# Will this change to a Trainium2 kernel pass its check?

The kernel runs 3 model parts in a row (gptneo, yuan, nllbd) on the 8 cores of one Trainium2 chip. It is written with Tile and Bass and kept as a source tree under src/, which a build step joins into one file. The check builds it, runs it in the instruction-level simulator with the race detector on, and compares the outputs with a reference. The source before the change passes.

## The change

~~~diff
--- a/src/schedule.py
+++ b/src/schedule.py
@@ -49,18 +49,23 @@
             turned.append(keys.turn_chunk(k, c, landed[c], free))
         warm.run(k, WARM_BANK, 48)
         tiles, root = y_norm.run(k)
-        qk, v, projected = project.run(k, tiles, root)
+        q = rope.rotated(k, 0, project.scaled(k, "q", project.product(k, "q", tiles), root))
         turned.append(keys.turn_chunk(k, AHEAD, landed[AHEAD], free))
-        qt, new = rope.run(k, qk)
-        k.pool.wait(projected)
-        memory.clear(k)
+        qt = rope.turned(k, q)
+        key = rope.rotated(k, 2, project.scaled(k, "k", project.product(k, "k", tiles), root))
+        new = rope.new_scores(k, key)
         emptied, kept = [], []
         for c in range(CHUNKS):
             if len(turned) < CHUNKS:
                 turned.append(keys.turn_chunk(k, len(turned), landed[len(turned)], free))
             scored = scores.chunk(k, c, turned[c][0], qt, emptied, kept)
         landed = [y_loads.cache(k, "v", c, (turned[c][1],)) for c in range(CHUNKS)]
-        normed, diag = soften.rows(k, kept[-1], new)
+        s = soften.folded(k, kept[-1])
+        projected = project.product(k, "v", tiles, emptied)
+        normed, diag = soften.rows(k, s, new)
+        v = project.scaled(k, "v", projected, root)
+        k.pool.wait(projected)
+        memory.clear(k)
         weights = soften.columns(k, normed)
         values.begin(k, v, diag)
         for c in range(CHUNKS):
--- a/src/yuan/config.py
+++ b/src/yuan/config.py
@@ -10,7 +10,7 @@
 SCALE = 0.088388348
 KEY_BANKS = (0, 1, 2, 3)
 TURN_BANKS = (6, 7)
-QK_BANK, V_BANK, Q_BANK = 4, 5, 6
+PROJECT_BANKS, Q_BANK = {"q": 4, "k": 6, "v": 5}, 7
 SCORE_BANKS = (4, 5)
 FOLD_BANK, BACK_BANKS = 6, (7, 4)
 MIX_BANKS = (0, 1)
--- a/src/yuan/project.py
+++ b/src/yuan/project.py
@@ -1,18 +1,17 @@
-from src.common.kinds import FN, OP
-from src.yuan.config import QK_BANK, TILES, V_BANK
-def run(k, tiles, root):
-    nc, pe, act, dve = k.nc, k.pe, k.act, k.dve
-    h, w = k.sb("y_h"), [k.sb("y_w" + n) for n in "qkv"]
-    out = [k.bank(QK_BANK)[:, 0:256], k.bank(QK_BANK)[:, 256:512], k.bank(V_BANK)[:, 0:256]]
+from src.common.kinds import FN
+from src.yuan.config import PROJECT_BANKS, TILES
+def product(k, name, tiles, after=()):
+    out = k.bank(PROJECT_BANKS[name])[:, 0:256]
+    k.pe.wait(*after)
     for t in range(TILES):
-        pe.wait(tiles[t])
-        for i in range(3):
-            m = nc.tensor.matmul(out=out[i], lhsT=h[:, t, :], rhs=w[i][:, t, :], start=t == 0 and i != 1, stop=t == TILES - 1, skip_group_check=True)
-    done, r = pe.mark(m), k.sb("y_stat")[:, 2:3]
-    k.ends(done, "y_wq", "y_wk", "y_wv")
-    act.wait(done, root)
-    qk = act.mark(nc.scalar.activation(out=k.sb("y_qk")[:].rearrange("p a b c -> p (a b c)"), in_=k.bank(QK_BANK), func=FN.Copy, scale=r))
-    dve.wait(done, root)
-    v = dve.mark(nc.vector.tensor_scalar(out=k.sb("y_vnew")[:].rearrange("p a b -> p (a b)"), in0=out[2], scalar1=r, scalar2=None, op0=OP.mult))
-    return qk, v, done
+        k.pe.wait(tiles[t])
+        m = k.nc.tensor.matmul(out=out, lhsT=k.sb("y_h")[:, t, :], rhs=k.sb("y_w" + name)[:, t, :], start=t == 0, stop=t == TILES - 1)
+    p = k.pe.mark(m)
+    k.ends(p, "y_w" + name)
+    return p
+def scaled(k, name, ready, root):
+    dest = {"q": k.sb("y_qk")[:, 0:2], "k": k.sb("y_qk")[:, 2:4], "v": k.sb("y_vnew")}[name]
+    dest = dest[:].rearrange("p a b -> p (a b)") if name == "v" else dest.rearrange("p a b c -> p (a b c)")
+    k.act.wait(ready, root)
+    return k.act.mark(k.nc.scalar.activation(out=dest, in_=k.bank(PROJECT_BANKS[name])[:, 0:256], func=FN.Copy, scale=k.sb("y_stat")[:, 2:3]))
 
--- a/src/yuan/rope.py
+++ b/src/yuan/rope.py
@@ -1,24 +1,28 @@
 from src.common import turn
 from src.common.kinds import OP
 from src.yuan.config import Q_BANK, SCALE
-def run(k, ready):
-    nc, dve = k.nc, k.dve
-    qk, t1, t2, rot, stat, angle = (k.sb(n) for n in ("y_qk", "y_t1", "y_t2", "y_rot", "y_stat", "turn"))
-    cos, sin = (angle[:, a:a + 64].unsqueeze(1).unsqueeze(1).broadcast_to([128, 4, 2, 64]) for a in (0, 64))
+def rotated(k, at, ready):
+    nc, dve, heads = k.nc, k.dve, slice(at, at + 2)
+    x, t1, t2, rot, angle = (k.sb(n) for n in ("y_qk", "y_t1", "y_t2", "y_rot", "turn"))
+    cos, sin = (angle[:, a:a + 64].unsqueeze(1).unsqueeze(1).broadcast_to([128, 2, 2, 64]) for a in (0, 64))
     dve.wait(ready)
-    dve.mark(nc.vector.tensor_tensor(out=t1[:], in0=qk[:], in1=cos, op=OP.mult))
-    dve.wait(dve.mark(nc.vector.tensor_tensor(out=t2[:], in0=qk[:], in1=sin, op=OP.mult)))
-    dve.mark(nc.vector.tensor_tensor(out=rot[:, :, 0, :], in0=t1[:, :, 0, :], in1=t2[:, :, 1, :], op=OP.subtract))
-    turned = dve.mark(nc.vector.tensor_tensor(out=rot[:, :, 1, :], in0=t1[:, :, 1, :], in1=t2[:, :, 0, :], op=OP.add))
-    k.pe.wait(turned)
-    q = turn.blocks(k, Q_BANK, [rot[:, i].rearrange("p a b -> p (a b)") for i in range(2)])
-    dve.wait(q)
-    pq = k.half(Q_BANK)[:, 0:256].rearrange("e (h t) -> e h t", h=2)
-    qt = dve.mark(nc.vector.tensor_copy(out=k.sb("y_qt")[:].rearrange("e t h -> e h t"), in_=pq))
+    dve.mark(nc.vector.tensor_tensor(out=t1[:, heads], in0=x[:, heads], in1=cos, op=OP.mult))
+    dve.wait(dve.mark(nc.vector.tensor_tensor(out=t2[:, heads], in0=x[:, heads], in1=sin, op=OP.mult)))
+    dve.mark(nc.vector.tensor_tensor(out=rot[:, heads, 0, :], in0=t1[:, heads, 0, :], in1=t2[:, heads, 1, :], op=OP.subtract))
+    return dve.mark(nc.vector.tensor_tensor(out=rot[:, heads, 1, :], in0=t1[:, heads, 1, :], in1=t2[:, heads, 0, :], op=OP.add))
+def turned(k, ready):
+    rot = k.sb("y_rot")
+    k.pe.wait(ready)
+    k.dve.wait(turn.blocks(k, Q_BANK, [rot[:, i].rearrange("p a b -> p (a b)") for i in range(2)]))
+    source = k.half(Q_BANK)[:, 0:256].rearrange("e (h t) -> e h t", h=2)
+    return k.dve.mark(k.nc.vector.tensor_copy(out=k.sb("y_qt")[:].rearrange("e t h -> e h t"), in_=source))
+def new_scores(k, ready):
+    nc, dve, rot, stat = k.nc, k.dve, k.sb("y_rot"), k.sb("y_stat")
+    dve.wait(ready)
     for i in range(2):
-        new = dve.mark(nc.vector.scalar_tensor_tensor(
-            out=t1[:, 0:1].rearrange("p a b c -> p (a b c)"), in0=rot[:, i].rearrange("p a b -> p (a b)"), scalar=-SCALE,
+        p = dve.mark(nc.vector.scalar_tensor_tensor(
+            out=k.sb("y_t1")[:, 0:1].rearrange("p a b c -> p (a b c)"), in0=rot[:, i].rearrange("p a b -> p (a b)"), scalar=-SCALE,
             in1=rot[:, 2 + i].rearrange("p a b -> p (a b)"), op0=OP.mult, op1=OP.mult, accum_out=stat[:, 4 + i:5 + i]))
-        dve.wait(new)
-    return qt, new
+        dve.wait(p)
+    return p
 
--- a/src/yuan/soften.py
+++ b/src/yuan/soften.py
@@ -1,18 +1,21 @@
-from src.common import turn, warm
+from src.common import turn
 from src.common.kinds import AX, FN, OP
 from src.yuan.config import BACK_BANKS, FOLD_BANK, GROUPS, PACK, RUN, SCALE, SPAN
-def rows(k, kept, new):
-    nc, pe, act, dve = k.nc, k.pe, k.act, k.dve
-    s = k.bank(FOLD_BANK)[:, 0:256].rearrange("p (a h s) -> p a h s", a=RUN, h=2)
+def scores(k):
+    return k.bank(FOLD_BANK)[:, 0:256].rearrange("p (a h s) -> p a h s", a=RUN, h=2)
+def folded(k, kept):
+    s = scores(k)
+    k.pe.wait(kept)
+    for a in range(RUN):
+        for n in ("y_high", "y_low"):
+            m = k.nc.tensor.matmul(out=s[:, a].rearrange("p h s -> p (h s)"), lhsT=k.sb(n)[:, a].rearrange("p n b -> p (n b)"), rhs=k.sb("fold")[:],
+                                   start=a == 0 and n == "y_high", stop=a == RUN - 1 and n == "y_low", skip_group_check=True)
+    return k.pe.mark(m)
+def rows(k, ready, new):
+    nc, act, dve, s = k.nc, k.act, k.dve, scores(k)
     e, pn, dg, stat = k.sb("y_pe"), k.sb("y_pn"), k.sb("y_dg"), k.sb("y_stat")
     fresh, top, low, gap, total = (stat[:, a:a + 2] for a in (4, 6, 8, 10, 12))
-    pe.wait(kept)
-    for a in range(RUN):
-        for n in ("y_high", "y_low"):
-            m = nc.tensor.matmul(out=s[:, a].rearrange("p h s -> p (h s)"), lhsT=k.sb(n)[:, a].rearrange("p n b -> p (n b)"), rhs=k.sb("fold")[:],
-                                 start=a == 0 and n == "y_high", stop=a == RUN - 1 and n == "y_low", skip_group_check=True)
-    dve.wait(pe.mark(m), new)
-    warm.run(k, BACK_BANKS[0], 12)
+    dve.wait(ready, new)
     dve.wait(dve.mark(nc.vector.tensor_reduce(out=top, in_=s.rearrange("p a h s -> p h a s"), axis=AX.XY, op=OP.max)))
     p = dve.mark(nc.vector.scalar_tensor_tensor(out=low, in0=top, scalar=-SCALE, in1=fresh, op0=OP.mult, op1=OP.min))
     dve.wait(p)
~~~

## Review

The diff moves the value projection and memory.clear later, splits the rope, and assigns new PSUM banks. What order does the schedule give to the yuan stage, and what stands after it?

~~~text
$ cat -n src/schedule.py | sed -n '1,80p'
1	from src.common import consts, vectors, warm
2	from src.common.exchange import Exchange
3	from src.common.kernel import Kernel
4	from src.gptneo import down, loads as g_loads, norm as g_norm, plan as g_plan, reduce, up
5	from src.gptneo.config import TURN_BANKS
6	from src.nllbd.config import CQ_BANK, UP_BANKS, WARM_BANK
7	from src.nllbd import claim, cross, finish, loads as n_loads, memory, mlp, plan as n_plan, residual, rows, self_in, self_mix
8	from src.yuan import keys, loads as y_loads, norm as y_norm, out, plan as y_plan, project, rope, scores, soften, values
9	from src.yuan.config import AHEAD, CHUNKS, EARLY
10	def shards(cols, rows, vec):
11	    heads = (None, cols[1], None, None)
12	    return {**g_loads.shards(cols, rows, vec), **y_loads.shards(cols, heads), **n_loads.shards(cols, rows, vec)}
13	def run(tc, ins, outs, stack):
14	    k = Kernel(tc, ins, outs, stack)
15	    nc = tc.nc
16	    consts.place(k.arena)
17	    vectors.place(k.arena)
18	    g_plan.place(k.arena)
19	    y_plan.place(k.arena)
20	    n_plan.place(k.arena)
21	    x = Exchange(k, stack, ["parts0", "y0", "mix", "y1", "mixa", "mixc", "parts1", "y2"], 8)
22	    with k.stage("gptneo"):
23	        landed = g_loads.inputs(k)
24	        ups, downs = g_loads.weights(k)
25	        small = vectors.load_early(k)
26	        ident = consts.make(k)
27	        late = vectors.load_late(k)
28	        k.table("exp")
29	        spread = vectors.spread_early(k, small, ident, TURN_BANKS[1])
30	        h = g_norm.run(k, landed, spread, ident)
31	        k.table("gelu")
32	        hid, up_read = up.run(k, h, ups)
33	        key_loads = [y_loads.cache(k, "k", c, (up_read,)) for c in range(AHEAD)]
34	        y_loads.weights(k)
35	        k.table("exp")
36	        vectors.spread_late(k, late, TURN_BANKS[0])
37	        down.run(k, hid, downs)
38	    x.swap_rows(k.arena.peek("parts0")[:], k.arena.peek("g_part")[:])
39	    free, turned = {}, []
40	    with k.stage("yuan_keys"):
41	        landed = key_loads + [y_loads.cache(k, "k", c, ()) for c in range(AHEAD, CHUNKS)]
42	        for c in range(EARLY):
43	            turned.append(keys.turn_chunk(k, c, landed[c], free))
44	    with k.stage("gptneo_sum"):
45	        reduce.run(k)
46	    x.gather_rows(k.arena.peek("y0")[:], k.arena.peek("g_ys")[:])
47	    with k.stage("yuan"):
48	        for c in range(EARLY, AHEAD):
49	            turned.append(keys.turn_chunk(k, c, landed[c], free))
50	        warm.run(k, WARM_BANK, 48)
51	        tiles, root = y_norm.run(k)
52	        qk, v, projected = project.run(k, tiles, root)
53	        turned.append(keys.turn_chunk(k, AHEAD, landed[AHEAD], free))
54	        qt, new = rope.run(k, qk)
55	        k.pool.wait(projected)
56	        memory.clear(k)
57	        emptied, kept = [], []
58	        for c in range(CHUNKS):
59	            if len(turned) < CHUNKS:
60	                turned.append(keys.turn_chunk(k, len(turned), landed[len(turned)], free))
61	            scored = scores.chunk(k, c, turned[c][0], qt, emptied, kept)
62	        landed = [y_loads.cache(k, "v", c, (turned[c][1],)) for c in range(CHUNKS)]
63	        normed, diag = soften.rows(k, kept[-1], new)
64	        weights = soften.columns(k, normed)
65	        values.begin(k, v, diag)
66	        for c in range(CHUNKS):
67	            mixed = values.chunk(k, c, landed[c], weights)
68	            if c % values.HALF == values.HALF - 1:
69	                values.finish(k, c // values.HALF, mixed)
70	        y_loads.out_weights(k, mixed)
71	        n_loads.memory(k, (projected, scored, kept[-1]))
72	        warm.run(k, WARM_BANK, 44)
73	    x.gather(k.arena.peek("mix")[:], k.arena.peek("y_mt")[:].rearrange("e h t -> e (h t)"))
74	    with k.stage("yuan_out"):
75	        claim.run(k)
76	        out.run(k)
77	        memory_turned = memory.turned(k)
78	        residual.begin(k)
79	        memory.projected(k, memory_turned)
80	    x.gather(k.arena.peek("y1")[:], k.arena.peek("y_ys")[:])
~~~

The schedule places the yuan tensors through y_plan. Which offsets does src/yuan/plan.py give to the yuan tensors?

~~~text
$ cat -n src/yuan/plan.py | sed -n '1,17p'
1	from src.common.kinds import BF, F32
2	from src.yuan.config import BLOCKS, CHUNKS, GROUPS, PACK, RUN, SPAN
3	KB = 1024
4	def place(arena):
5	    arena.plan("flow", 0, *((f"y_kv{c}", [128, BLOCKS, 128], BF) for c in range(CHUNKS)))
6	    arena.plan("keys", 0, ("y_kt", [128, CHUNKS * BLOCKS, 128], BF))
7	    arena.plan("keys", 44 * KB, ("y_pn", [128, RUN, PACK, 2, SPAN], BF))
8	    arena.plan("near", 0, *((f"y_w{n}", [128, 16, 256], BF) for n in "qkvo"))
9	    arena.plan("near", 16 * KB, ("y_blk", [128, PACK, 2, RUN, GROUPS], BF))
10	    arena.plan("work", 0, ("y_h", [128, 16, 128], BF), ("y_qk", [128, 4, 2, 64], F32), ("y_t1", [128, 4, 2, 64], F32), ("y_t2", [128, 4, 2, 64], F32),
11	               ("y_rot", [128, 4, 2, 64], BF), ("y_qt", [128, 128, 2], BF), ("y_dg", [128, 2, 128], BF), ("y_pe", [128, RUN, 2, SPAN], F32),
12	               ("y_mt", [128, 2, 128], BF), ("y_vnew", [128, 2, 128], BF), ("y_ys", [128, 256], BF))
13	    arena.plan("work", 0, ("y_high", [128, RUN, GROUPS, PACK], BF), ("y_low", [128, RUN, GROUPS, PACK], BF))
14	    arena.plan("near", 0, ("y_own0", [128, BLOCKS, PACK, 2], F32), ("y_own1", [128, BLOCKS, PACK, 2], F32), ("y_sum", [128, BLOCKS, PACK], F32))
15	    arena.plan("work", 6 * KB, ("y_sq1", [128, 1024], BF), ("y_sq2", [128, 1024], BF))
16	    arena.plan("fixed", 7 * KB - 64, ("y_stat", [128, 16], F32))
17	    arena.plan("mail", 8 * KB, ("mix", [128, 8, 256], BF), ("y1", [128, 8, 256], BF))
~~~

The diff changes the bank names in src/yuan/config.py. What are the remaining constants of that file, such as EARLY, AHEAD and CHUNKS?

~~~text
$ cat -n src/yuan/config.py | sed -n '1,17p'
1	TILES = 16
2	CHUNKS = 8
3	RUN = 8
4	PACK = RUN // 2
5	SPAN = 128 // RUN
6	GROUPS = 128 // PACK
7	PER_CHUNK = GROUPS // CHUNKS
8	BLOCKS = PER_CHUNK * RUN
9	EARLY, AHEAD = 2, 4
10	SCALE = 0.088388348
11	KEY_BANKS = (0, 1, 2, 3)
12	TURN_BANKS = (6, 7)
13	QK_BANK, V_BANK, Q_BANK = 4, 5, 6
14	SCORE_BANKS = (4, 5)
15	FOLD_BANK, BACK_BANKS = 6, (7, 4)
16	MIX_BANKS = (0, 1)
17	OUT_BANK = 2
~~~

The diff hands emptied from scores.chunk to the value projection. What does scores.chunk append to emptied and kept, and which banks does it write?

~~~text
$ cat -n src/yuan/scores.py | sed -n '1,24p'
1	from src.common.kinds import OP
2	from src.yuan.config import BLOCKS, CHUNKS, PACK, PER_CHUNK, RUN, SCORE_BANKS
3	def chunk(k, c, keys, queries, emptied, kept):
4	    nc, dve, pool, kt, qt = k.nc, k.dve, k.pool, k.sb("y_kt"), k.sb("y_qt")
5	    out = k.bank(SCORE_BANKS[c % 2])[:, 0:BLOCKS * RUN].rearrange("p (n q) -> p n q", q=RUN)
6	    k.pe.wait(queries, *keys, *emptied[c - 2:c - 1] if c > 1 else ())
7	    for j in range(BLOCKS):
8	        group = c * PER_CHUNK + j // RUN
9	        m = nc.tensor.matmul(out=out[:, j, :], lhsT=kt[:, c * BLOCKS + j, :], rhs=qt[:, group * PACK:group * PACK + PACK, :].rearrange("e b h -> e (b h)"),
10	                             start=j == 0, stop=j == BLOCKS - 1, skip_group_check=True)
11	    p = k.pe.mark(m)
12	    own = k.sb(f"y_own{c % 2}")
13	    dve.wait(p, *kept[c - 2:c - 1] if c > 1 else ())
14	    mine = k.sb("blocks")[:].unsqueeze(1).broadcast_to([128, BLOCKS, RUN])
15	    emptied.append(dve.mark(nc.vector.tensor_tensor(out=own[:].rearrange("p n b h -> p n (b h)"), in0=out, in1=mine, op=OP.mult)))
16	    lane, engine = (dve, nc.vector) if c == CHUNKS - 1 else (pool, nc.gpsimd)
17	    score = k.sb("y_sum")
18	    lane.wait(emptied[-1], *kept[-1:])
19	    lane.wait(lane.mark(engine.tensor_tensor(out=score[:], in0=own[:, :, :, 0], in1=own[:, :, :, 1], op=OP.add)))
20	    score = score[:].rearrange("p (n a) b -> p n a b", a=RUN)
21	    high, low = (k.sb(n)[:, :, c * PER_CHUNK:c * PER_CHUNK + PER_CHUNK, :].rearrange("p a n b -> p n a b") for n in ("y_high", "y_low"))
22	    lane.wait(lane.mark(engine.tensor_copy(out=high, in_=score)))
23	    kept.append(lane.mark(engine.tensor_tensor(out=low, in0=score, in1=high, op=OP.subtract)))
24	    return p
~~~

The diff splits rows and drops the warm.run call in src/yuan/soften.py. What do rows and columns wait for before the split?

~~~text
$ cat -n src/yuan/soften.py | sed -n '1,48p'
1	from src.common import turn, warm
2	from src.common.kinds import AX, FN, OP
3	from src.yuan.config import BACK_BANKS, FOLD_BANK, GROUPS, PACK, RUN, SCALE, SPAN
4	def rows(k, kept, new):
5	    nc, pe, act, dve = k.nc, k.pe, k.act, k.dve
6	    s = k.bank(FOLD_BANK)[:, 0:256].rearrange("p (a h s) -> p a h s", a=RUN, h=2)
7	    e, pn, dg, stat = k.sb("y_pe"), k.sb("y_pn"), k.sb("y_dg"), k.sb("y_stat")
8	    fresh, top, low, gap, total = (stat[:, a:a + 2] for a in (4, 6, 8, 10, 12))
9	    pe.wait(kept)
10	    for a in range(RUN):
11	        for n in ("y_high", "y_low"):
12	            m = nc.tensor.matmul(out=s[:, a].rearrange("p h s -> p (h s)"), lhsT=k.sb(n)[:, a].rearrange("p n b -> p (n b)"), rhs=k.sb("fold")[:],
13	                                 start=a == 0 and n == "y_high", stop=a == RUN - 1 and n == "y_low", skip_group_check=True)
14	    dve.wait(pe.mark(m), new)
15	    warm.run(k, BACK_BANKS[0], 12)
16	    dve.wait(dve.mark(nc.vector.tensor_reduce(out=top, in_=s.rearrange("p a h s -> p h a s"), axis=AX.XY, op=OP.max)))
17	    p = dve.mark(nc.vector.scalar_tensor_tensor(out=low, in0=top, scalar=-SCALE, in1=fresh, op0=OP.mult, op1=OP.min))
18	    dve.wait(p)
19	    g = dve.mark(nc.vector.tensor_tensor(out=gap, in0=low, in1=fresh, op=OP.subtract))
20	    act.wait(p)
21	    for i in range(2):
22	        act.mark(nc.scalar.activation(out=e[:, :, i, :], in_=s[:, :, i, :], func=FN.Exp, bias=low[:, i:i + 1], scale=SCALE, accum_out=total[:, i:i + 1]))
23	    act.wait(g)
24	    dve.wait(act.mark(nc.scalar.activation(out=gap, in_=gap, func=FN.Exp)))
25	    dve.wait(dve.mark(nc.vector.tensor_tensor(out=total, in0=total, in1=gap, op=OP.add)))
26	    dve.wait(dve.mark(nc.vector.reciprocal(out=total, in_=total)))
27	    for i in range(2):
28	        each = e[:, :, i, :].unsqueeze(2).broadcast_to([128, RUN, PACK, SPAN])
29	        p = dve.mark(nc.vector.tensor_scalar(out=pn[:, :, :, i, :], in0=each, scalar1=total[:, i:i + 1], scalar2=None, op0=OP.mult))
30	    dve.wait(dve.mark(nc.vector.tensor_tensor(out=gap, in0=gap, in1=total, op=OP.mult)))
31	    for i in range(2):
32	        d = dve.mark(nc.vector.tensor_scalar(out=dg[:, i, :], in0=k.sb("ident")[:], scalar1=gap[:, i:i + 1], scalar2=None, op0=OP.mult))
33	    return p, d
34	def columns(k, ready):
35	    nc, dve, pn, blk, half = k.nc, k.dve, k.sb("y_pn"), k.sb("y_blk"), GROUPS // 2
36	    k.pe.wait(ready)
37	    blocks = [pn[:, a].rearrange("p b h s -> p (b h s)") for a in range(RUN)]
38	    points = []
39	    back = [turn.blocks(k, BACK_BANKS[a // 8], blocks[a:a + 8]) for a in range(0, RUN, 8)]
40	    for g in (slice(0, half), slice(half, GROUPS)):
41	        for i in range(2):
42	            for j, p in enumerate(back):
43	                dve.wait(p)
44	                source = k.half(BACK_BANKS[j]).rearrange("p (a n b) -> p b a n", a=8, b=PACK)[:, :, :, g]
45	                own = k.sb("blocks")[:].rearrange("p (b h) -> p b h", h=2)[:, :, i].unsqueeze(2).unsqueeze(3).broadcast_to([128, PACK, 8, half])
46	                done = dve.mark(nc.vector.tensor_tensor(out=blk[:, :, i, 8 * j:8 * j + 8, g], in0=source, in1=own, op=OP.mult))
47	        points.append(done)
48	    return points
~~~

The schedule takes tiles and root from y_norm.run. Which points are these, and which engine marks them?

~~~text
$ cat -n src/yuan/norm.py | sed -n '1,19p'
1	from src.common import norm, turn
2	from src.common.consts import EPS
3	from src.common.vectors import gain
4	from src.common.kinds import FN, OP
5	from src.yuan.config import TILES, TURN_BANKS
6	def run(k):
7	    nc, act, dve = k.nc, k.act, k.dve
8	    x, h, stat = k.sb("y0"), k.sb("y_h"), k.sb("y_stat")
9	    low = turn.blocks(k, TURN_BANKS[0], [x[:, t::TILES] for t in range(8)])
10	    high = turn.blocks(k, TURN_BANKS[1], [x[:, t::TILES] for t in range(8, 16)])
11	    a = act.mark(nc.scalar.activation(out=k.sb("y_sq1")[:], in_=x[:, 0:1024], func=FN.Square, accum_out=stat[:, 0:1]))
12	    p = dve.mark(nc.vector.scalar_tensor_tensor(out=k.sb("y_sq2")[:], in0=x[:, 1024:2048], scalar=1.0, in1=x[:, 1024:2048],
13	                                                op0=OP.mult, op1=OP.mult, accum_out=stat[:, 1:2]))
14	    dve.wait(a, p)
15	    p = dve.mark(nc.vector.tensor_tensor(out=stat[:, 3:4], in0=stat[:, 0:1], in1=stat[:, 1:2], op=OP.add))
16	    root = norm.inverse_root(k, stat[:, 2:3], stat[:, 3:4], EPS["yuan"], p, scale=1.0 / 2048)
17	    g = gain(k, "yuan_g_a")
18	    tiles = turn.scaled_dve(k, TURN_BANKS[0], h, g[:, 0:8], None, low) + turn.scaled_act(k, TURN_BANKS[1], h[:, 8:16, :], g[:, 8:16], None, high)
19	    return tiles, root
~~~

The printed plan puts y_h, y_high and y_low from work 0, so the moved v product may read overwritten bytes. Other hazards are banks 4 to 7, y_blk over y_wv, y_own over y_wq, memory.clear, and waits on emptied. The old source stands in src/yuan/project.py, whose read of y_h preceded the scores. What is the exact old order of product, scaling and ends, to compare with the diff?

~~~text
$ cat -n src/yuan/project.py | sed -n '1,17p'
1	from src.common.kinds import FN, OP
2	from src.yuan.config import QK_BANK, TILES, V_BANK
3	def run(k, tiles, root):
4	    nc, pe, act, dve = k.nc, k.pe, k.act, k.dve
5	    h, w = k.sb("y_h"), [k.sb("y_w" + n) for n in "qkv"]
6	    out = [k.bank(QK_BANK)[:, 0:256], k.bank(QK_BANK)[:, 256:512], k.bank(V_BANK)[:, 0:256]]
7	    for t in range(TILES):
8	        pe.wait(tiles[t])
9	        for i in range(3):
10	            m = nc.tensor.matmul(out=out[i], lhsT=h[:, t, :], rhs=w[i][:, t, :], start=t == 0 and i != 1, stop=t == TILES - 1, skip_group_check=True)
11	    done, r = pe.mark(m), k.sb("y_stat")[:, 2:3]
12	    k.ends(done, "y_wq", "y_wk", "y_wv")
13	    act.wait(done, root)
14	    qk = act.mark(nc.scalar.activation(out=k.sb("y_qk")[:].rearrange("p a b c -> p (a b c)"), in_=k.bank(QK_BANK), func=FN.Copy, scale=r))
15	    dve.wait(done, root)
16	    v = dve.mark(nc.vector.tensor_scalar(out=k.sb("y_vnew")[:].rearrange("p a b -> p (a b)"), in0=out[2], scalar1=r, scalar2=None, op0=OP.mult))
17	    return qk, v, done
~~~

The old products of q, k and v in src/yuan/project.py lines 7 to 10 ran before scores.chunk in src/schedule.py. The simulator's treatment of an aliased read decides between a reported bad read and only bad values. Do the library files hold a check of reads against the tensor that last wrote the bytes?

~~~text
$ grep -rnE 'uninitiali[sz]ed|no longer (holds|owned)|was overwritten|since been|another (tile|tensor)|stale (read|data)|bad read|garbage' lib/concourse
(library or docs, not printed)
~~~

The grep pointed to lib/concourse/bass_interp_rust.pyi lines 453 to 465, where the uninitialised-read check also seems to concern bytes of another tensor. What does the comment there say, and is the check on by default?

~~~text
$ cat -n lib/concourse/bass_interp_rust.pyi | sed -n '435,480p'
(library or docs, not printed)
~~~

The stub comment for the simulator's shadow memory says that its check, on by default, raises on a read whose bytes are unwritten or belong to a different tensor that wrote them last; the comment has it switched off in a run that does not put its data values to the test. With y_high and y_low on the bytes of y_h, does the moved value product stop the changed kernel there?

## Verdict

1. The change moves the v product from before scores.chunk to after soften.folded, so its lhsT y_h is now read later.
2. plan.py lines 10 and 13 place y_h at work 0 (16*128*2 = 4096 bytes) and y_high, y_low from work 0 too (each 8*32*4*2 = 2048 bytes). The two halves cover y_h exactly.
3. Before, project.py lines 7 to 10 read y_h for q, k and v on PE ahead of the scores, and scores.py lines 21 to 23 then overwrote it. That order was the guard of the overlap.
4. Now y_norm writes y_h, scores.chunk writes y_high and y_low for chunks 0 to 7, folded waits on kept[-1] on PE, and the v product then reads y_h. The accesses are ordered, so no race, but the bytes belong to y_high and y_low. The shadow memory raises by default on such a read.
5. Other hazards: y_own over y_wq is written after the score matmuls, behind the q product on PE. y_blk over y_wv is written after the back transposes, behind the v product. memory.clear follows projected. Banks 6 and 7 are reused after the waits on tiles. Bank 6 for the fold follows kept[-1], marked on DVE behind the wait for the k scaling. Bank 5 follows emptied. No cycle was found: projected depends on emptied, and the pool wait comes after the scores.
6. The risk that weighs most is step 4, and it fires.

Forecast: bad read.

## The check

~~~text
tile_stack_gptneo_yuan_nllbd.py: 48 modules, 1126 lines
E   concourse.bass_interp.WorkerFailure: Worker process crashed during simulation: 1 (exit code 1), 2 (exit code 1), 3 (exit code 1), 4 (exit code 1), 5 (exit code 1), 6 (exit code 1), 7 (exit code 1), 8 (exit code 1)
E   Worker 1 raised RuntimeError: Attempt to read data for sbuf tensor timed_kernel/y_h_143 (id: 54) accessed memory that's potentially conflicting with
E     - timed_kernel/y_high_154 (debug: Some(OpDebugInfo(OpDebugInfoData { op_name: None, tensorizer_id: None, filename: Some("tile_stack_gptneo_yuan_nllbd.py"), lineno: Some(60), bass_funcname: Some("common_arena__Arena.plan"), kernel_name: Some("test_tile_stack_gptneo_yuan_nllbd:timed_kernel"), 
E    [len(self.mem_ids) = 110]
E   caused by RuntimeError: in instruction I-1532: OpDebugInfo(OpDebugInfoData { op_name: None, tensorizer_id: None, filename: Some("tile_stack_gptneo_yuan_nllbd.py"), lineno: Some(853), bass_funcname: Some("yuan_project__product"), kernel_name: Some("test_tile_stack_gptneo_yuan_nllbd:timed_kernel"), 
E   (The other workers' errors are in this exception's `raised`, and on stderr.)
1 failed
~~~

## Finding the cause

The output answers the last question: the read of y_h in yuan_project__product was refused because y_high lay on its bytes. A new place for y_high and y_low is one way to part them. Which lines of src/ name y_qk, y_t1, y_t2, y_sq1 or y_sq2, or plan tensors in the work region?

~~~text
$ grep -rnE '"work"|y_t1|y_t2|y_sq|y_qk' src
src/gptneo/plan.py:4:    arena.plan("work", 0, ("g_x", [128, 2048], BF), ("g_xn", [128, 2048], BF), ("g_h", [128, 16, 128], BF))
src/gptneo/plan.py:5:    arena.plan("work", 12 * 1024, ("g_stat", [128, 28], F32))
src/gptneo/plan.py:6:    arena.plan("work", 4 * 1024, ("g_part", [128, 2048], BF), ("g_hid", [128, 8, 128], BF))
src/gptneo/plan.py:7:    arena.plan("work", 12 * 1024, ("g_ys", [16, 2048], BF))
src/common/arena.py:9:    "work": 16 * KB,
src/yuan/norm.py:11:    a = act.mark(nc.scalar.activation(out=k.sb("y_sq1")[:], in_=x[:, 0:1024], func=FN.Square, accum_out=stat[:, 0:1]))
src/yuan/norm.py:12:    p = dve.mark(nc.vector.scalar_tensor_tensor(out=k.sb("y_sq2")[:], in0=x[:, 1024:2048], scalar=1.0, in1=x[:, 1024:2048],
src/yuan/project.py:13:    dest = {"q": k.sb("y_qk")[:, 0:2], "k": k.sb("y_qk")[:, 2:4], "v": k.sb("y_vnew")}[name]
src/yuan/rope.py:6:    x, t1, t2, rot, angle = (k.sb(n) for n in ("y_qk", "y_t1", "y_t2", "y_rot", "turn"))
src/yuan/rope.py:24:            out=k.sb("y_t1")[:, 0:1].rearrange("p a b c -> p (a b c)"), in0=rot[:, i].rearrange("p a b -> p (a b)"), scalar=-SCALE,
src/yuan/plan.py:10:    arena.plan("work", 0, ("y_h", [128, 16, 128], BF), ("y_qk", [128, 4, 2, 64], F32), ("y_t1", [128, 4, 2, 64], F32), ("y_t2", [128, 4, 2, 64], F32),
src/yuan/plan.py:13:    arena.plan("work", 0, ("y_high", [128, RUN, GROUPS, PACK], BF), ("y_low", [128, RUN, GROUPS, PACK], BF))
src/yuan/plan.py:15:    arena.plan("work", 6 * KB, ("y_sq1", [128, 1024], BF), ("y_sq2", [128, 1024], BF))
~~~

The message names instruction I-1532 in product, and src/ now holds the changed kernel. What is the exact order of the rotated, turned and new_scores steps in src/yuan/rope.py, which decide when their scratch is dead?

~~~text
$ cat -n src/yuan/rope.py | sed -n '1,28p'
1	from src.common import turn
2	from src.common.kinds import OP
3	from src.yuan.config import Q_BANK, SCALE
4	def rotated(k, at, ready):
5	    nc, dve, heads = k.nc, k.dve, slice(at, at + 2)
6	    x, t1, t2, rot, angle = (k.sb(n) for n in ("y_qk", "y_t1", "y_t2", "y_rot", "turn"))
7	    cos, sin = (angle[:, a:a + 64].unsqueeze(1).unsqueeze(1).broadcast_to([128, 2, 2, 64]) for a in (0, 64))
8	    dve.wait(ready)
9	    dve.mark(nc.vector.tensor_tensor(out=t1[:, heads], in0=x[:, heads], in1=cos, op=OP.mult))
10	    dve.wait(dve.mark(nc.vector.tensor_tensor(out=t2[:, heads], in0=x[:, heads], in1=sin, op=OP.mult)))
11	    dve.mark(nc.vector.tensor_tensor(out=rot[:, heads, 0, :], in0=t1[:, heads, 0, :], in1=t2[:, heads, 1, :], op=OP.subtract))
12	    return dve.mark(nc.vector.tensor_tensor(out=rot[:, heads, 1, :], in0=t1[:, heads, 1, :], in1=t2[:, heads, 0, :], op=OP.add))
13	def turned(k, ready):
14	    rot = k.sb("y_rot")
15	    k.pe.wait(ready)
16	    k.dve.wait(turn.blocks(k, Q_BANK, [rot[:, i].rearrange("p a b -> p (a b)") for i in range(2)]))
17	    source = k.half(Q_BANK)[:, 0:256].rearrange("e (h t) -> e h t", h=2)
18	    return k.dve.mark(k.nc.vector.tensor_copy(out=k.sb("y_qt")[:].rearrange("e t h -> e h t"), in_=source))
19	def new_scores(k, ready):
20	    nc, dve, rot, stat = k.nc, k.dve, k.sb("y_rot"), k.sb("y_stat")
21	    dve.wait(ready)
22	    for i in range(2):
23	        p = dve.mark(nc.vector.scalar_tensor_tensor(
24	            out=k.sb("y_t1")[:, 0:1].rearrange("p a b c -> p (a b c)"), in0=rot[:, i].rearrange("p a b -> p (a b)"), scalar=-SCALE,
25	            in1=rot[:, 2 + i].rearrange("p a b -> p (a b)"), op0=OP.mult, op1=OP.mult, accum_out=stat[:, 4 + i:5 + i]))
26	        dve.wait(p)
27	    return p
~~~

The message names y_high against y_h in the changed kernel. Which changed lines of src/schedule.py fix the order of rope, scores, fold and the value product?

~~~text
$ cat -n src/schedule.py | sed -n '47,80p'
47	    with k.stage("yuan"):
48	        for c in range(EARLY, AHEAD):
49	            turned.append(keys.turn_chunk(k, c, landed[c], free))
50	        warm.run(k, WARM_BANK, 48)
51	        tiles, root = y_norm.run(k)
52	        q = rope.rotated(k, 0, project.scaled(k, "q", project.product(k, "q", tiles), root))
53	        turned.append(keys.turn_chunk(k, AHEAD, landed[AHEAD], free))
54	        qt = rope.turned(k, q)
55	        key = rope.rotated(k, 2, project.scaled(k, "k", project.product(k, "k", tiles), root))
56	        new = rope.new_scores(k, key)
57	        emptied, kept = [], []
58	        for c in range(CHUNKS):
59	            if len(turned) < CHUNKS:
60	                turned.append(keys.turn_chunk(k, len(turned), landed[len(turned)], free))
61	            scored = scores.chunk(k, c, turned[c][0], qt, emptied, kept)
62	        landed = [y_loads.cache(k, "v", c, (turned[c][1],)) for c in range(CHUNKS)]
63	        s = soften.folded(k, kept[-1])
64	        projected = project.product(k, "v", tiles, emptied)
65	        normed, diag = soften.rows(k, s, new)
66	        v = project.scaled(k, "v", projected, root)
67	        k.pool.wait(projected)
68	        memory.clear(k)
69	        weights = soften.columns(k, normed)
70	        values.begin(k, v, diag)
71	        for c in range(CHUNKS):
72	            mixed = values.chunk(k, c, landed[c], weights)
73	            if c % values.HALF == values.HALF - 1:
74	                values.finish(k, c // values.HALF, mixed)
75	        y_loads.out_weights(k, mixed)
76	        n_loads.memory(k, (projected, scored, kept[-1]))
77	        warm.run(k, WARM_BANK, 44)
78	    x.gather(k.arena.peek("mix")[:], k.arena.peek("y_mt")[:].rearrange("e h t -> e (h t)"))
79	    with k.stage("yuan_out"):
80	        claim.run(k)
~~~

The lines show y_qk, y_t1 and y_t2 used in src/yuan/project.py and src/yuan/rope.py, ahead of the scores at src/schedule.py line 61, with y_sq1 and y_sq2 used in src/yuan/norm.py. Does placing y_high and y_low at work 6 KB, over y_t1 and y_t2, let the kernel pass?

The message names a read of y_h in yuan_project__product on bytes last written through y_high. src/yuan/plan.py lines 10 and 13 place y_h, y_high and y_low from work 0, so the 2048 bytes of y_high and the 2048 of y_low cover the 4096 of y_h. The change moved the v product to src/schedule.py line 64, after scores.chunk at line 61 has written y_high and y_low. Placed at 6 KB, these cover y_t1 and y_t2 (2048 bytes each, from 4096 + 2048 = 6144). DVE makes its last use of y_t2 in rotated for k, line 55, and of y_t1 in new_scores, line 56, both ahead of the emptied mark that the pool engine awaits in src/yuan/scores.py line 18.

~~~diff
--- a/src/yuan/plan.py
+++ b/src/yuan/plan.py
@@ -10,7 +10,7 @@
     arena.plan("work", 0, ("y_h", [128, 16, 128], BF), ("y_qk", [128, 4, 2, 64], F32), ("y_t1", [128, 4, 2, 64], F32), ("y_t2", [128, 4, 2, 64], F32),
                ("y_rot", [128, 4, 2, 64], BF), ("y_qt", [128, 128, 2], BF), ("y_dg", [128, 2, 128], BF), ("y_pe", [128, RUN, 2, SPAN], F32),
                ("y_mt", [128, 2, 128], BF), ("y_vnew", [128, 2, 128], BF), ("y_ys", [128, 256], BF))
-    arena.plan("work", 0, ("y_high", [128, RUN, GROUPS, PACK], BF), ("y_low", [128, RUN, GROUPS, PACK], BF))
+    arena.plan("work", 6 * KB, ("y_high", [128, RUN, GROUPS, PACK], BF), ("y_low", [128, RUN, GROUPS, PACK], BF))
     arena.plan("near", 0, ("y_own0", [128, BLOCKS, PACK, 2], F32), ("y_own1", [128, BLOCKS, PACK, 2], F32), ("y_sum", [128, BLOCKS, PACK], F32))
     arena.plan("work", 6 * KB, ("y_sq1", [128, 1024], BF), ("y_sq2", [128, 1024], BF))
     arena.plan("fixed", 7 * KB - 64, ("y_stat", [128, 16], F32))
~~~

The kernel likely passes: y_h stays intact until the v product, and y_high and y_low reuse the bytes of y_t1 and y_t2 once DVE has finished with them, in an order that the emptied marks carry to the pool engine.

~~~text
tile_stack_gptneo_yuan_nllbd.py: 48 modules, 1126 lines
Relative error of output 0 in the simulator: 2.825e-03
Relative error of output 1 in the simulator: 4.173e-03
Relative error of output 2 in the simulator: 6.447e-03
1 passed
~~~

## Why

In src/yuan/plan.py, y_h and the pair y_high, y_low were planned from work 0, and the pair's two 2048-byte tiles cover the 4096 bytes of y_h. Before the change, src/yuan/project.py read y_h for q, k and v ahead of scores.chunk, which writes the pair. The change put the v product behind the scores and soften.folded in src/schedule.py, and the run stopped in yuan_project__product on a read of y_h reported as potentially conflicting with y_high. With the pair alone moved to 6 KB, over y_t1 and y_t2, the check passed, which ties the failure to that placement. In these versions, the pair failed on bytes of y_h that the v product read after the pair's writes, and held where the earlier tiles had their last use before those writes.

Read before the verdict: src/schedule.py:1-80, src/yuan/plan.py:1-17, src/yuan/config.py:1-17, src/yuan/scores.py:1-24, src/yuan/soften.py:1-48, src/yuan/norm.py:1-19, src/yuan/project.py:1-17, lib/concourse/bass_interp_rust.pyi:435-480.
